# Will this change to a Trainium2 kernel pass its check?

The kernel runs 3 model parts in a row (ditl, santa, persimmon) on the 8 cores of one Trainium2 chip. It is written with Tile and Bass and kept as a source tree under src/, which a build step joins into one file. The check builds it, runs it in the instruction-level simulator with the race detector on, and compares the outputs with a reference. The source before the change passes.

## The change

~~~diff
--- a/src/common/norm.py
+++ b/src/common/norm.py
@@ -1,4 +1,4 @@
-from src.common.types import ADD, MUL, POW, SUB
+from src.common.types import ADD, BF16, MUL, POW, SUB
 def stats(nc, s, x, work, i):
     return s.dve.up(nc.vector.bn_stats(out=work[:, 6 * i : 6 * i + 6], in_=x))
 def normalise(nc, s, out, x, work, groups, eps, minus_half, rows=slice(0, 128)):
@@ -15,11 +15,13 @@
             for i, part in enumerate(x)]
 def chunks(x):
     return [x[:, i : i + 512] for i in range(0, x.shape[1], 512)]
+def places(env, first, n):
+    return [(env.arena.bank(first + 2 * (k // 8) + (k % 8 > 4)).bitcast(BF16)[:, at * 128 : (at + 1) * 128]) for k in range(n) for at in ((k % 8) % 5,)]
 def turn(nc, s, banks, cols, ident, ready):
     for k, (dst, src) in enumerate(zip(banks, cols)):
         if k % 4 == 0:
             nc.tensor.wait_ge(s.dve.sem, ready[k // 4])
         last = nc.tensor.transpose(dst, src, ident)
-        if (k + 1) % 4 == 0:
+        if k % 8 in (4, 7):
             yield s.pe.up(last)
 
--- a/src/ditl/layer.py
+++ b/src/ditl/layer.py
@@ -62,10 +62,10 @@
         attention.run(env, m)
         for g, mix in enumerate((m.mix0, m.mix1)):
             exchange.scatter(cc, 5, m.mixes[:, :, g, :], mix[:], "R p (S i) -> S p R i", wait=g == 1, acquire=m.mixes[:])
-        warm.up(env, 6, 7)
+        warm.up(env, 4, 7)
         mod.columns(env, m, 1, 1)
         mod.gate(env, m, 0, 0)
-        warm.up(env, 4, 7)
+        warm.up(env, 8, 7)
 def feed_forward_half(env, load_next):
     m = env.ditl
     out.run(env, m)
--- a/src/ditl/ln.py
+++ b/src/ditl/ln.py
@@ -1,17 +1,17 @@
 from src.common import norm
 from src.common.section import section
-from src.common.types import ACT, ADD, BF16, MUL
+from src.common.types import ACT, ADD, MUL
 from src.ditl import config as cfg
 def turned(env, m, s, x):
     nc, c = env.nc, env.consts
     ready = norm.normalise(nc, s, m.xn[:], norm.chunks(x), m.work, 2, cfg.EPS, c.minus_half)
-    banks = [env.arena.bank(2 + k // 4).bitcast(BF16)[:, (k % 4) * 128 : (k % 4 + 1) * 128] for k in range(8)]
+    banks = norm.places(env, 2, 8)
     return banks, list(norm.turn(nc, s, banks, [m.xn[:, k * 128 : (k + 1) * 128] for k in range(8)], c.ident[:], ready))
 def modulated(env, m, s, out, banks, first):
     nc = env.nc
     for k in range(8):
         shift, scale = (m.cols[:, i + k : i + k + 1] for i in (first, first + 8))
-        if k < 4:
+        if k < 5:
             s.dve.up(nc.vector.tensor_scalar(out=out[:, k, :], in0=banks[k], scalar1=scale, scalar2=shift, op0=MUL, op1=ADD))
         else:
             s.act.up(nc.scalar.activation(out[:, k, :], banks[k], ACT.Identity, bias=shift, scale=scale))
--- a/src/persimmon/keys.py
+++ b/src/persimmon/keys.py
@@ -1,20 +1,23 @@
 from src.common.groups import Groups
 from src.common.section import section
 from src.common.types import BF16
-def turn(env, m, j, banks=(0, 1, 2, 3)):
-    nc, a, c, kr = env.nc, env.arena, env.consts, env.stream.get(f"c_k{j}")
-    with section(env, f"c_keys{j}", j % 2) as s:
+def turn(env, m, banks=(0, 1, 2, 3)):
+    nc, a, c = env.nc, env.arena, env.consts
+    with section(env, "c_keys") as s:
         groups = Groups(env, s, banks)
-        for n in range(4):
+        for n in range(12):
+            kr = env.stream.get(f"c_k{n // 4}")
+            pair = kr[:, 2 * (n % 4) : 2 * (n % 4) + 2, :]
             def matmuls(bank):
                 for i in range(8):
-                    src = kr[:, 2 * n + i // 4, (i % 4) * 128 : (i % 4 + 1) * 128]
-                    last = nc.tensor.transpose(bank.bitcast(BF16)[:, i * 128 : (i + 1) * 128], src, c.ident[:])
+                    last = nc.tensor.transpose(bank.bitcast(BF16)[:, i * 128 : (i + 1) * 128], pair[:, i // 4, (i % 4) * 128 : (i % 4 + 1) * 128], c.ident[:])
                 return last
-            eng, up, copy = ((nc.vector, s.dve, nc.vector.tensor_copy), (nc.scalar, s.act, nc.scalar.copy))[n % 2]
-            out = kr[:, 2 * n : 2 * n + 2, :].rearrange("p g f -> p (g f)")
-            groups.run(matmuls, (eng, up, lambda bank: [copy(out, bank.bitcast(BF16))]))
-        s.free(s.pe, kr, c.ident, *a.banks(*banks))
-        s.free(s.dve, kr, *a.banks(*banks))
-        s.free(s.act, kr, *a.banks(*banks))
+            eng, up, copy = ((nc.vector, s.dve, nc.vector.tensor_copy), (nc.scalar, s.act, nc.scalar.copy))[n % 2 and n < 11]
+            groups.run(matmuls, (eng, up, lambda bank: [copy(pair.rearrange("p g f -> p (g f)"), bank.bitcast(BF16))]))
+            if n % 4 == 3:
+                for up in (s.pe, s.dve, s.act):
+                    s.free(up, kr)
+        s.free(s.pe, c.ident, *a.banks(*banks))
+        s.free(s.dve, *a.banks(*banks))
+        s.free(s.act, *a.banks(*banks))
 
--- a/src/persimmon/layer.py
+++ b/src/persimmon/layer.py
@@ -5,8 +5,8 @@
     m = env.persimmon = env.arena.table("c", plan.TABLE)
     prepare.load(env, m)
     prepare.coefficients(env, m)
-def turn_keys(env, part):
-    keys.turn(env, env.persimmon, part)
+def turn_keys(env):
+    keys.turn(env, env.persimmon)
 def load_projection(env, i):
     weights.projection(env, i)
 def load_values(env, js):
--- a/src/santa/layer.py
+++ b/src/santa/layer.py
@@ -38,17 +38,15 @@
         attention.run(env, m)
         for g, mix in ((1, m.mix1), (0, m.mix0)):
             exchange.scatter(cc, 3, m.mixes[:, :, :, 64 * g : 64 * g + 48], mix[:], "R p h (S i) -> S p R h i", wait=g == 0, acquire=m.mixes[:])
-    warm.up(env, 20, 3)
+    warm.up(env, 32, 3)
     at = {name: env.pack_b.at[name][0] for name in env.pack_b.at}
     with tc.collective(replica_groups=ALL, shared_outs=[env.y0_all[:, :, :], m.h2s1[:]], sems=2) as cc:
         ditl.finish(env, cc, 1)
         out.run(env, m, x, (at["g_m"], at["b_m"]))
         exchange.gather(cc, 0, m.h2s1[:], m.h2[:, 1], "R p k i -> S p R k i")
     env.b_up = at["b_up"]
-    out.add_bias(env, m)
-    for j in range(3):
-        persimmon.turn_keys(env, j)
-    warm.up(env, 14, 7)
+    persimmon.turn_keys(env)
+    warm.up(env, 4, 7)
 def down(env, cc, slot, g, nb):
     m = env.santa
     part = ffn.down(env, m, g, nb)
@@ -70,6 +68,8 @@
         for part in range(4):
             ffn.up(env, m, 1, part, env.b_up, hold_pool=part == 0)
             stream.pause()
+            if part == 1:
+                out.add_bias(env, m)
             if part == 0:
                 exchange.gather(cc, 6, m.h2s0[:], m.h2[:, 0], "R p k i -> S p R k i")
         ditl.store(env, (0,))
--- a/src/santa/ln.py
+++ b/src/santa/ln.py
@@ -10,12 +10,12 @@
         for i in range(2):
             norm.stats(nc, s, x[:, i * 512 : (i + 1) * 512], m.work, i)
         ready = norm.normalise(nc, s, m.xn[:], norm.chunks(x), m.work, 2, cfg.EPS, c.minus_half)[-1]
-        banks = [a.bank(k // 4).bitcast(BF16)[:, (k % 4) * 128 : (k % 4 + 1) * 128] for k in range(8)]
+        banks = norm.places(env, 0, 8)
         one, two = norm.turn(nc, s, banks, [m.xn[:, k:1024:8] for k in range(8)], c.ident[:], [ready] * 2)
-        for eng, up, n, lo, copy in ((nc.vector, s.dve, one, 0, nc.vector.tensor_copy), (nc.scalar, s.act, two, 4, nc.scalar.copy)):
+        for i, (eng, up, n, lo, hi, copy) in enumerate(((nc.vector, s.dve, one, 0, 5, nc.vector.tensor_copy), (nc.scalar, s.act, two, 5, 8, nc.scalar.copy))):
             eng.wait_ge(s.pe.sem, n)
-            src = halves(a.bank(lo // 4).bitcast(BF16)[:, 0:512].rearrange("p (k t) -> p k t", k=4))
-            up.up(copy(m.xt[:, :, lo : lo + 4, :], src))
+            src = halves(a.bank(i).bitcast(BF16)[:, 0 : (hi - lo) * 128].rearrange("p (k t) -> p k t", k=hi - lo))
+            up.up(copy(m.xt[:, :, lo:hi, :], src))
         nc.scalar.preload_act_table(ACT.Exp)
         s.free(s.dve, x, m.xn, m.work, m.xt, c.minus_half, *a.banks(0))
         s.free(s.act, m.xt, *a.banks(0))
@@ -24,11 +24,11 @@
 def second(env, m, s, cols):
     nc, c, a = env.nc, env.consts, env.arena
     ready = norm.normalise(nc, s, m.xn2[:], norm.chunks(m.x1), m.work, 4, cfg.EPS, c.minus_half)
-    banks = [a.bank(k // 4).bitcast(BF16)[:, (k % 4) * 128 : (k % 4 + 1) * 128] for k in range(16)]
+    banks = norm.places(env, 0, 16)
     for b, n in enumerate(norm.turn(nc, s, banks, [m.xn2[:, k * 128 : (k + 1) * 128] for k in range(16)], c.ident[:], ready)):
         eng = (nc.vector, nc.scalar)[b % 2]
         eng.wait_ge(s.pe.sem, n)
-        for k in range(4 * b, 4 * b + 4):
+        for k in range(8 * (b // 2) + 5 * (b % 2), 8 * (b // 2) + (5, 8)[b % 2]):
             gain, bias = (m.cols[:, i + k : i + k + 1] for i in cols)
             out, src = m.h2[:, :, k, :], banks[k].rearrange("p (g i) -> p g i", g=2)[:, :, 0:48]
             if b % 2 == 0:
--- a/src/santa/out.py
+++ b/src/santa/out.py
@@ -32,9 +32,12 @@
     with section(env, "b_bd", 0) as s:
         for nb in range(4):
             part = slice(nb * 512, (nb + 1) * 512)
-            last = bias.start(nc, a.bank(4 + nb), c.ones, m.brow, 2 + nb // 2, slice(nb % 2 * 512, (nb % 2 + 1) * 512), stop=True)
+            bank = a.bank(6 + nb % 2)
+            if nb > 1:
+                nc.tensor.wait_ge(s.dve.sem, nb - 1)
+            last = bias.start(nc, bank, c.ones, m.brow, 2 + nb // 2, slice(nb % 2 * 512, (nb % 2 + 1) * 512), stop=True)
             nc.vector.wait_ge(s.pe.sem, s.pe.up(last))
-            s.dve.up(nc.vector.tensor_tensor(out=m.x1[:, part], in0=a.bank(4 + nb), in1=m.x1[:, part], op=ADD))
-        s.free(s.pe, m.brow, c.ones, *a.banks(4, 5, 6, 7))
-        s.free(s.dve, m.x1, *a.banks(4, 5, 6, 7))
+            s.dve.up(nc.vector.tensor_tensor(out=m.x1[:, part], in0=bank, in1=m.x1[:, part], op=ADD))
+        s.free(s.pe, m.brow, c.ones, *a.banks(6, 7))
+        s.free(s.dve, m.x1, *a.banks(6, 7))
 
--- a/src/santa/plan.py
+++ b/src/santa/plan.py
@@ -10,7 +10,7 @@
     "cols": ([128, 44], F32, T + 6688),
     "bias": ([128, 4], F32, T + 6880),
     "work": ([128, 64], F32, A + 8 * KB),
-    "brow": ([128, 1024], BF16, A + 67 * KB),
+    "brow": ([128, 1024], BF16, A),
     "xn": ([128, 1024], BF16, A + 6 * KB),
     "xt": ([128, 2, 8, 48], BF16, A + 40 * KB),
     "xs0": ([128, 8, 8, 48], BF16, A + 12 * KB),
~~~

## Review

The diff moves the tile brow in src/santa/plan.py from offset A + 67 KB to offset A, and it delays out.add_bias in src/santa/layer.py. Which tiles in the plan lie at A and within the 2 KB that brow takes there, and what are their sizes?

~~~text
$ cat -n src/santa/plan.py | sed -n '1,60p'
1	from src.common.types import BF16, F32, KB
2	A = 4 * KB
3	T = A + 196 * KB
4	TABLE = {
5	    "wf": ([128, 8, 512], BF16, A + 44 * KB),
6	    "ga": ([128, 2, 2, 8], BF16, A + 58 * KB + 512),
7	    "ga32": ([128, 2, 2, 8], F32, A + 58 * KB + 576),
8	    "fold": ([128, 2, 256], F32, A + 59 * KB),
9	    "rows": ([44, 128], BF16, A + 96 * KB),
10	    "cols": ([128, 44], F32, T + 6688),
11	    "bias": ([128, 4], F32, T + 6880),
12	    "work": ([128, 64], F32, A + 8 * KB),
13	    "brow": ([128, 1024], BF16, A + 67 * KB),
14	    "xn": ([128, 1024], BF16, A + 6 * KB),
15	    "xt": ([128, 2, 8, 48], BF16, A + 40 * KB),
16	    "xs0": ([128, 8, 8, 48], BF16, A + 12 * KB),
17	    "xs1": ([128, 8, 8, 48], BF16, A + 18 * KB),
18	    "kv": ([128, 2, 96], BF16, A + 42 * KB),
19	    "kvs": ([128, 8, 2, 96], BF16, A + 24 * KB),
20	    "q": ([128, 2, 768], BF16, A + 28 * KB),
21	    "kt": ([128, 768], BF16, A + 31 * KB),
22	    "vt": ([128, 768], BF16, A + 32 * KB + 512),
23	    "v": ([128, 6, 128], BF16, A + 34 * KB),
24	    "mixes": ([128, 8, 2, 128], BF16, A + 36 * KB),
25	    "p": ([128, 3, 768], BF16, A + 44 * KB),
26	    "pt": ([128, 2, 768], BF16, A + 49 * KB),
27	    "mixq": ([128, 2, 128], BF16, A + 52 * KB),
28	    "nm": ([128, 12], F32, A + 52 * KB + 512),
29	    "sums": ([128, 12], F32, A + 52 * KB + 576),
30	    "rec": ([128, 12], F32, A + 52 * KB + 640),
31	    "mix0": ([128, 2, 384], BF16, A + 64 * KB),
32	    "mix1": ([128, 2, 384], BF16, A + 65 * KB + 512),
33	    "x1": ([128, 2048], F32, A + 12 * KB),
34	    "xn2": ([128, 2048], BF16, A + 20 * KB),
35	    "h2": ([128, 2, 16, 48], BF16, A + 24 * KB),
36	    "h2s1": ([128, 8, 16, 48], BF16, A + 40 * KB),
37	    "h2s0": ([128, 8, 16, 48], BF16, A + 52 * KB),
38	    "hid0": ([128, 8, 384], BF16, A + 28 * KB),
39	    "hid1": ([128, 8, 384], BF16, A + 34 * KB),
40	    "part0": ([128, 3, 512], BF16, A + 20 * KB),
41	    "part1": ([128, 3, 512], BF16, A + 23 * KB),
42	    "part2": ([128, 3, 512], BF16, A),
43	    **{f"z{i}": ([128, 3, 512], BF16, A + (64 + 3 * i) * KB) for i in range(4)},
44	    **{f"y{i}": ([128, 512], BF16, A + (4 + i) * KB) for i in range(4)},
45	}
~~~

In src/santa/plan.py brow (line 13, 2 KB after the change) would start at A, where part2 (line 42) also lies, 3 x 512 BF16 = 3 KB; y0 starts at A + 4 KB (line 44). z1 starts at A + 67 KB, brow's old place. Hazards: part2 over brow, and ditl or persimmon tiles at A. In which order does src/santa/layer.py load brow, run add_bias and run down?

~~~text
$ cat -n src/santa/layer.py | sed -n '1,80p'
1	from src.common import exchange, warm
2	from src.common.types import ALL
3	from src.ditl import layer as ditl
4	from src.persimmon import layer as persimmon
5	from src.persimmon import weights as persimmon_weights
6	from src.santa import attention, ffn, fold, ln, out, plan, qkv, weights
7	def load(env):
8	    env.santa = env.arena.table("b", plan.TABLE)
9	    env.pack_b = fold.load(env, env.santa)
10	    env.nc.vector.memset(env.santa.mixes[:], 0.0)
11	def early(env):
12	    nc, m = env.nc, env.santa
13	    env.pack_b.turn(nc, env.arena.bank(3), env.consts.ident)
14	    fold.bias(env, m)
15	    weights.out(env, range(4))
16	def attention_half(env):
17	    tc, m, x = env.tc, env.santa, env.ditl.y
18	    warm.up(env, 6, 7)
19	    ln.first(env, m, x)
20	    env.pack_b.out(env.nc, m.cols[:], "b_q", "b_m")
21	    fold.bias_out(env, m)
22	    with tc.collective(replica_groups=ALL, shared_outs=[m.xs0[:], m.xs1[:], m.kvs[:], m.mixes[:]], sems=4) as cc:
23	        exchange.gather(cc, 0, m.xs1[:], m.xt[:, 1], "R p k i -> S p R k i")
24	        qkv.keys_values(env, m)
25	        exchange.gather(cc, 2, m.kvs[:], m.kv[:], "R p k t -> S p R k t")
26	        exchange.gather(cc, 1, m.xs0[:], m.xt[:, 0], "R p k i -> S p R k i")
27	        env.stream.hold()
28	        weights.out(env, range(4, 8))
29	        weights.up(env, (0, 1))
30	        out.load(env, m)
31	        persimmon.load(env)
32	        env.stream.hold()
33	        weights.up(env, (2, 3))
34	        persimmon_weights.keys(env)
35	        warm.up(env, 12, 3)
36	        qkv.queries(env, m)
37	        qkv.order(env, m)
38	        attention.run(env, m)
39	        for g, mix in ((1, m.mix1), (0, m.mix0)):
40	            exchange.scatter(cc, 3, m.mixes[:, :, :, 64 * g : 64 * g + 48], mix[:], "R p h (S i) -> S p R h i", wait=g == 0, acquire=m.mixes[:])
41	    warm.up(env, 20, 3)
42	    at = {name: env.pack_b.at[name][0] for name in env.pack_b.at}
43	    with tc.collective(replica_groups=ALL, shared_outs=[env.y0_all[:, :, :], m.h2s1[:]], sems=2) as cc:
44	        ditl.finish(env, cc, 1)
45	        out.run(env, m, x, (at["g_m"], at["b_m"]))
46	        exchange.gather(cc, 0, m.h2s1[:], m.h2[:, 1], "R p k i -> S p R k i")
47	    env.b_up = at["b_up"]
48	    out.add_bias(env, m)
49	    for j in range(3):
50	        persimmon.turn_keys(env, j)
51	    warm.up(env, 14, 7)
52	def down(env, cc, slot, g, nb):
53	    m = env.santa
54	    part = ffn.down(env, m, g, nb)
55	    exchange.scatter(cc, slot, getattr(m, f"z{nb}")[:], part[:], "R (S i) t f -> S (R i) t f", i=16)
56	def add_up(env, cc, slot, g, nb, which):
57	    m, dst = env.santa, env.y1[g][nb]
58	    y = ffn.add_up(env, m, g, nb, which, env.persimmon.work if g else None)
59	    exchange.to_core_0(env, cc, slot, [dst[r] for r in range(8)], y, dst)
60	def store(env, g, nb):
61	    cols = slice(nb * 512, (nb + 1) * 512)
62	    with exchange.on_core_0(env):
63	        env.nc.sync.dma_start(out=env.outs[1][384 * g : 384 * g + 384, cols].rearrange("(r i) f -> r i f", i=48), in_=env.y1[g][nb])
64	def block_1(env):
65	    tc, m, stream = env.tc, env.santa, env.stream
66	    stream.hold()
67	    weights.down(env)
68	    landing = [m.h2s0[:], m.z0[:], m.z1[:], m.z2[:], m.z3[:], env.y1[1][0:2]]
69	    with tc.collective(replica_groups=ALL, shared_outs=landing, sems=7) as cc:
70	        for part in range(4):
71	            ffn.up(env, m, 1, part, env.b_up, hold_pool=part == 0)
72	            stream.pause()
73	            if part == 0:
74	                exchange.gather(cc, 6, m.h2s0[:], m.h2[:, 0], "R p k i -> S p R k i")
75	        ditl.store(env, (0,))
76	        for nb in range(4):
77	            down(env, cc, nb, 1, nb)
78	            stream.pause()
79	            if nb == 0:
80	                ditl.store(env, (2,))
~~~

The lines show brow's load (out.load, line 30), out.run (line 45), add_bias (line 48), and then block_1 with landing tiles z0 to z3 (line 68); the change would run add_bias after ffn.up of part 1. That is before down at line 77. How does src/santa/out.py load brow, and which banks and waits do run and add_bias use?

~~~text
$ cat -n src/santa/out.py | sed -n '1,45p'
1	from src.common import bias, norm
2	from src.common.section import section
3	from src.common.types import ADD
4	from src.santa import ln
5	def load(env, m):
6	    halves = [env.ins[name][h : h + 1024] for name in ("santa_b_o", "santa_b_down") for h in (0, 1024)]
7	    bias.load(env.nc.sync, m.brow, halves)
8	def run(env, m, x, cols):
9	    nc, a, c = env.nc, env.arena, env.consts
10	    ws = [env.stream.get(f"b_o{j}") for j in range(8)]
11	    with section(env, "b_out", 1) as s:
12	        for nb in range(4):
13	            bank, part, half = a.bank(4 + nb), slice(nb * 512, (nb + 1) * 512), slice(nb % 2 * 512, (nb % 2 + 1) * 512)
14	            bias.start(nc, bank, c.ones, m.brow, nb // 2, half)
15	            for k in range(16):
16	                last = nc.tensor.matmul(bank, m.mixes[:, k // 2, k % 2, :], ws[k // 2][:, k % 2, part], start=False, stop=k == 15)
17	                if nb + k == 0:
18	                    env.stream.go(nc.tensor)
19	            nc.vector.wait_ge(s.pe.sem, s.pe.up(last))
20	            n = s.dve.up(nc.vector.tensor_tensor(out=m.x1[:, part], in0=bank, in1=x[:, half], op=ADD))
21	            nc.vector.wait_ge(s.dve.sem, n)
22	            norm.stats(nc, s, m.x1[:, part], m.work, nb)
23	        s.free(s.pe, *ws, m.mixes, m.brow, c.ones, *a.banks(4, 5, 6, 7))
24	        s.free(s.dve, x, *a.banks(4, 5, 6, 7))
25	        ln.second(env, m, s, cols)
26	        s.free(s.pe, m.xn2, c.ident, *a.banks(0, 2))
27	        s.free(s.dve, m.x1, m.xn2, m.work, m.cols, m.h2, *a.banks(0, 2))
28	        s.free(s.act, m.h2, m.cols, *a.banks(0, 2))
29	        s.free(s.pool, m.work, c.minus_half)
30	def add_bias(env, m):
31	    nc, a, c = env.nc, env.arena, env.consts
32	    with section(env, "b_bd", 0) as s:
33	        for nb in range(4):
34	            part = slice(nb * 512, (nb + 1) * 512)
35	            last = bias.start(nc, a.bank(4 + nb), c.ones, m.brow, 2 + nb // 2, slice(nb % 2 * 512, (nb % 2 + 1) * 512), stop=True)
36	            nc.vector.wait_ge(s.pe.sem, s.pe.up(last))
37	            s.dve.up(nc.vector.tensor_tensor(out=m.x1[:, part], in0=a.bank(4 + nb), in1=m.x1[:, part], op=ADD))
38	        s.free(s.pe, m.brow, c.ones, *a.banks(4, 5, 6, 7))
39	        s.free(s.dve, m.x1, *a.banks(4, 5, 6, 7))
~~~

The same diff moves brow to A in src/santa/plan.py and reuses PSUM banks 6 and 7 in add_bias of src/santa/out.py. Ordering may rest on the arena and on section and stream. Which plan lines in src/ place tiles at A with no offset or low offsets, or define A itself?

~~~text
$ grep -rnE ', (A|A \+ [0-3] \* KB.*|A \+ 512)\)|^A = |^[A-Z] = .*KB' src
src/ditl/plan.py:2:A = 4 * KB
src/ditl/plan.py:4:    "x": ([128, 1024], BF16, A),
src/ditl/plan.py:5:    "x1": ([128, 1024], F32, A + 2 * KB),
src/santa/plan.py:2:A = 4 * KB
src/santa/plan.py:3:T = A + 196 * KB
src/santa/plan.py:42:    "part2": ([128, 3, 512], BF16, A),
src/persimmon/plan.py:2:A = 4 * KB
src/persimmon/plan.py:3:T = A + 196 * KB
src/persimmon/plan.py:8:    "t": ([128, 768], F32, A),
src/persimmon/plan.py:9:    "qkv": ([48, 3, 4, 64], F32, A),
src/persimmon/plan.py:10:    "qd": ([48, 4, 2, 64], BF16, A + 3 * KB),
src/persimmon/plan.py:20:    "ys": ([48, 8, 256], BF16, A),
~~~

In src/santa/out.py brow is read by run (line 14) and add_bias (line 35). The grep shows ditl x (src/ditl/plan.py line 4, 2 KB at A) and persimmon t, qkv and ys also at A. persimmon.load follows out.load in src/santa/layer.py (lines 30 and 31). How large are the persimmon tiles at A, and what does the rest of its plan hold?

~~~text
$ cat -n src/persimmon/plan.py | sed -n '1,40p'
1	from src.common.types import BF16, F32, KB
2	A = 4 * KB
3	T = A + 196 * KB
4	TABLE = {
5	    "xn": ([128, 2048], BF16, A + 34 * KB),
6	    "h": ([128, 16, 48], BF16, A + 38 * KB),
7	    "hs": ([128, 16, 48], BF16, A + 40 * KB),
8	    "t": ([128, 768], F32, A),
9	    "qkv": ([48, 3, 4, 64], F32, A),
10	    "qd": ([48, 4, 2, 64], BF16, A + 3 * KB),
11	    "v": ([48, 4, 64], BF16, A + 39 * KB + 512),
12	    "rot": ([48, 2, 4, 64], F32, A + 26 * KB),
13	    "t2": ([48, 2, 4, 64], F32, A + 10 * KB),
14	    "sel": ([128, 192, 8], F32, A + 40 * KB),
15	    "px": ([128, 24, 9, 8], BF16, A + 46 * KB),
16	    "rec": ([128, 192], F32, A + 50 * KB),
17	    "u": ([128, 192], BF16, A + 51 * KB),
18	    "vp": ([64, 192], F32, A + 34 * KB),
19	    "mixes": ([128, 8, 2, 48], BF16, A + 36 * KB + 512),
20	    "ys": ([48, 8, 256], BF16, A),
21	    "bias": ([48, 3, 256], BF16, T),
22	    "base": ([48, 256], F32, T + 1536),
23	    "xr": ([48, 256], BF16, T + 2560),
24	    "bo": ([48, 256], BF16, T + 3072),
25	    "y": ([48, 256], BF16, T + 2560),
26	    "qm": ([128, 24, 2, 8], BF16, T + 4096),
27	    "s9": ([128, 24, 9], F32, T + 4864),
28	    "p9": ([128, 24, 9], BF16, T + 5728),
29	    "e9": ([128, 24, 9], F32, A + 34 * KB + 768),
30	    "small": ([128, 4, 32], F32, A + 35 * KB + 608),
31	    "mix": ([128, 2, 48], BF16, A + 9 * KB + 256),
32	    "gb": ([128, 2, 16], BF16, A + 9 * KB + 448),
33	    "gains": ([48, 2, 64], BF16, A + 9 * KB + 512),
34	    "angle": ([48, 2, 16], BF16, A + 9 * KB + 768),
35	    "cf": ([48, 2, 64], F32, T + 3584),
36	    "sf": ([48, 2, 32], F32, A + 8 * KB + 512),
37	    "work": ([128, 32], F32, A + 8 * KB + 768),
38	    "ss": ([48, 24], F32, A + 9 * KB),
39	    "newc": ([48, 2, 4, 16], F32, T + 6176),
40	}
~~~

Persimmon t, qkv and ys and ditl x share A with the moved brow. The order of their uses against out.load, out.run and add_bias decides the hazard. Where in src/ are ditl x and brow named, and where are section and arena defined?

~~~text
$ grep -rnE 'm\.(t|qkv|qd|ys|x|brow)\b|part2|part\{|"part|def (section|free|table|hold|pause|go|load|coefficients|add_bias|run|turn|get|up|banks|bank|block_[0-9]|finish)\b|^class ' src
src/ditl/layer.py:11:        (nc.sync, nc.scalar)[i % 2].dma_start(out=m.x[p : p + n, :], in_=rows)
src/ditl/layer.py:82:def finish(env, cc, slot):
src/ditl/plan.py:16:    "part0": ([16, 128], BF16, A + 9 * KB + 288),
src/ditl/plan.py:17:    "part1": ([32, 128], BF16, A + 9 * KB + 544),
src/ditl/mod.py:5:def load(env, m):
src/ditl/ln.py:22:            norm.stats(nc, s, m.x[:, i * 512 : (i + 1) * 512], m.work, i)
src/ditl/ln.py:23:        banks, _ = turned(env, m, s, m.x)
src/ditl/ln.py:24:        s.free(s.dve, m.x, m.xn, m.work, c.minus_half)
src/ditl/attention.py:25:    def turn(t):
src/ditl/attention.py:52:def run(env, m):
src/ditl/weights.py:16:def up(env, js):
src/ditl/ffn.py:6:def up(env, m):
src/ditl/ffn.py:30:            bias.start(nc, a.bank(nb), c.ones, m.brow, 2, slice(nb * 512, (nb + 1) * 512))
src/ditl/ffn.py:40:        s.free(s.pe, m.hid, m.brow, c.ones, *a.banks(0, 1))
src/ditl/qkv.py:4:def load(env, m):
src/ditl/qkv.py:5:    bias.load(env.nc.gpsimd, m.brow, [env.ins[name][:] for name in ("ditl_b_v", "ditl_b_o", "ditl_b_down")])
src/ditl/qkv.py:41:            bias.start(nc, ps, c.ones, m.brow, 0, cols)
src/ditl/qkv.py:47:        s.free(s.pe, m.h, m.brow, c.ones, *ws, *a.banks(6, 7))
src/ditl/out.py:13:def run(env, m):
src/ditl/out.py:19:            bias.start(nc, a.bank(nb), c.ones, m.brow, 1, cols)
src/ditl/out.py:25:            residual(env, m, s, m.x1, m.x, nb, a.bank(nb), m.gate0)
src/ditl/out.py:27:        s.free(s.pe, *ws, m.mixes, m.brow, c.ones, *a.banks(0))
src/ditl/out.py:28:        s.free(s.dve, m.tmp, m.x, m.x1, m.gate0, m.work, *a.banks(0))
src/ditl/pipeline.py:3:class Unit:
src/ditl/pipeline.py:7:class Pipeline:
src/ditl/pipeline.py:27:    def turn(self, unit, k):
src/ditl/pipeline.py:41:    def run(self, units):
src/schedule.py:4:def run(env):
src/common/norm.py:18:def turn(nc, s, banks, cols, ident, ready):
src/common/warm.py:2:def up(env, n, bank, which=0):
src/common/bias.py:1:def load(eng, rows, vectors):
src/common/section.py:3:class Count:
src/common/section.py:6:    def up(self, inst, by=1):
src/common/section.py:10:class Section:
src/common/section.py:15:    def free(self, count, *tensors, at=None):
src/common/section.py:18:def section(env, name, which=0):
src/common/arena.py:4:class Arena:
src/common/arena.py:18:    def table(self, layer, rows):
src/common/arena.py:23:    def bank(self, i, n=1):
src/common/arena.py:25:    def banks(self, *which):
(101 lines in all)
~~~

persimmon t, qkv (3 KB) lie over brow at A, ditl x too; out.load is ahead of persimmon.load. Where in src/ are norm.turn, part2, turn_keys and add_bias used, and where are persimmon, santa and ditl called?

~~~text
$ grep -rnE 'norm\.turn|turned\(|ln\.modulated|modulated\(|\bpart2|f"part|m\.t\[|m\.t\b|turn_keys|add_bias|persimmon\.[a-z_]+\(|santa\.[a-z_0-9]+\(|ditl\.[a-z_0-9]+\(|m\.ys' src
src/ditl/layer.py:46:            qkv.turned(env, m, name, own, 48 + 8 * i, i)
src/ditl/ln.py:5:def turned(env, m, s, x):
src/ditl/ln.py:9:    return banks, list(norm.turn(nc, s, banks, [m.xn[:, k * 128 : (k + 1) * 128] for k in range(8)], c.ident[:], ready))
src/ditl/ln.py:10:def modulated(env, m, s, out, banks, first):
src/ditl/ln.py:23:        banks, _ = turned(env, m, s, m.x)
src/ditl/ln.py:30:        modulated(env, m, s, m.h, banks, cfg.C_SHIFT1)
src/ditl/ln.py:35:    banks, (a, b) = turned(env, m, s, m.x1)
src/ditl/ln.py:38:    modulated(env, m, s, m.h2, banks, cfg.C_SHIFT2)
src/ditl/qkv.py:12:def turned(env, m, name, out, first, which):
src/schedule.py:5:    ditl.attention_half(env)
src/schedule.py:6:    ditl.feed_forward_half(env, santa.load)
src/schedule.py:7:    santa.early(env)
src/schedule.py:8:    santa.attention_half(env)
src/schedule.py:9:    santa.block_1(env)
src/schedule.py:10:    santa.block_0(env)
src/santa/layer.py:31:        persimmon.load(env)
src/santa/layer.py:44:        ditl.finish(env, cc, 1)
src/santa/layer.py:48:    out.add_bias(env, m)
src/santa/layer.py:50:        persimmon.turn_keys(env, j)
src/santa/layer.py:75:        ditl.store(env, (0,))
src/santa/layer.py:80:                ditl.store(env, (2,))
src/santa/layer.py:82:                persimmon.load_projection(env, nb - 1)
src/santa/layer.py:90:        ditl.store(env, (1, 3))
src/santa/layer.py:95:        persimmon.load_values(env, (0,))
src/santa/layer.py:96:        persimmon.norm(env)
src/santa/layer.py:97:        persimmon.share(env, cc, 0, 5)
src/santa/layer.py:102:        persimmon.project(env)
src/santa/layer.py:103:        persimmon.load_values(env, (1, 2))
src/santa/layer.py:104:        persimmon.rotate(env)
src/santa/layer.py:107:        persimmon.load_output(env)
src/santa/layer.py:113:        persimmon.score(env)
src/santa/layer.py:118:        persimmon.weigh(env)
src/santa/layer.py:119:        persimmon.mix(env, cc, 0)
src/santa/layer.py:125:        persimmon.output(env, cc, 1)
src/santa/layer.py:129:        persimmon.finish(env)
src/santa/plan.py:42:    "part2": ([128, 3, 512], BF16, A),
src/santa/ln.py:14:        one, two = norm.turn(nc, s, banks, [m.xn[:, k:1024:8] for k in range(8)], c.ident[:], [ready] * 2)
src/santa/ln.py:28:    for b, n in enumerate(norm.turn(nc, s, banks, [m.xn2[:, k * 128 : (k + 1) * 128] for k in range(16)], c.ident[:], ready)):
src/santa/ffn.py:30:    part = (m.part0, m.part1, m.part2, m.part0)[nb] if g else (m.part0, m.part1)[nb % 2]
src/santa/out.py:30:def add_bias(env, m):
(44 lines in all)
~~~

The last grep was cut at 40 of 44 lines, and the users of section, arena and Groups remain open. What do the definitions in src/common/arena.py contain?

~~~text
$ grep -rnE '^ *(def|class|return|self|with|for|if|nc|eng|yield|tile|t|last|count|up|sem|inst|env|tc|bank|while|else|out|base|a)\b' src/common/arena.py
4:class Arena:
5:    def __init__(self, nc, stack):
6:        self.nc = nc
7:        self.base = -(-nc.sbuf_base // 32) * 32
8:        self.slab = stack.enter_context(nc.sbuf_tensor("slab", [P, SLAB // 4], F32))
11:        self.psum = [pairs[0], pairs[0], pairs[1], pairs[1], *(nc.alloc_psum_tensor(f"bank{i}", [P, 1, BANK], F32) for i in range(4, 8))]
12:    def place(self, name, shape, dtype, at):
14:        for d in shape[1:]:
17:        return self.nc.alloc_sbuf_tensor_at(name, list(shape), dtype, offset=self.base + at)
18:    def table(self, layer, rows):
19:        out = Table()
20:        for name, (shape, dtype, at) in rows.items():
22:        return out
23:    def bank(self, i, n=1):
24:        return self.psum[i][:, :, :] if n == 2 else self.psum[i][:, i % 2 if i < 4 else 0, :]
25:    def banks(self, *which):
26:        return list({id(self.psum[i]): self.psum[i] for i in which}.values())
27:class Table:
~~~

norm.turn is called in ditl/ln.py and santa/ln.py in the shown lines, while lines 41 to 44 of 44 were cut. Banks 0 and 1 are one PSUM tensor, likewise 2 and 3 (arena.py line 11). Which other callers of norm.turn, uses of persimmon t and placings of y0_all, y1 and stream slots exist in src/?

~~~text
$ grep -rnE 'y0_all *=|y1 *=|\.y = |place\(|alloc_sbuf|[^a-z]turn\(nc, s|m\.t\[|m\.qkv\[|m\.ys\[|"y[01]?"|"hid|, A \+ [0-9] \* KB\)|tmp\"|sem_clear|wait_for|tile_critical|release|def (start|get|hold|pause|go)\b' src
src/ditl/layer.py:5:def start(env):
src/ditl/plan.py:5:    "x1": ([128, 1024], F32, A + 2 * KB),
src/ditl/plan.py:6:    "xn": ([128, 1024], BF16, A + 6 * KB),
src/ditl/plan.py:7:    "work": ([128, 64], F32, A + 8 * KB),
src/ditl/plan.py:18:    "y": ([128, 1024], BF16, A + 10 * KB),
src/ditl/plan.py:20:    "hid": ([128, 32, 128], BF16, A + 28 * KB),
src/ditl/plan.py:38:    "tmp": ([128, 1024], F32, A + 80 * KB),
src/ditl/ln.py:9:    return banks, list(norm.turn(nc, s, banks, [m.xn[:, k * 128 : (k + 1) * 128] for k in range(8)], c.ident[:], ready))
src/common/norm.py:18:def turn(nc, s, banks, cols, ident, ready):
src/common/bias.py:4:def start(nc, bank, ones, rows, i, cols, stop=False):
src/common/section.py:21:    with env.tc.tile_critical(name=name, done=done):
src/common/arena.py:12:    def place(self, name, shape, dtype, at):
src/common/arena.py:17:        return self.nc.alloc_sbuf_tensor_at(name, list(shape), dtype, offset=self.base + at)
src/common/arena.py:21:            setattr(out, name, self.place(f"{layer}_{name}", shape, dtype, at))
src/common/stream.py:12:    def hold(self):
src/common/stream.py:14:    def pause(self):
src/common/stream.py:17:        with self.env.tc.tile_critical(name="pause", done={(self.paused, 1): []}):
src/common/stream.py:20:    def go(self, engine):
src/common/stream.py:25:        t = self.env.arena.place(f"w_{name}", shape, BF16, at)
src/common/stream.py:27:        with self.env.tc.tile_critical(name=f"load_{name}", done=done):
src/common/stream.py:36:    def get(self, name):
src/common/env.py:8:        self.y0_all = self.nc.dram_tensor("y0_all", [8, 128, 1024], BF16)
src/common/env.py:9:        self.y1 = [self.nc.dram_tensor(f"y1_{g}", [4, 8, 48, 512], BF16) for g in range(2)]
src/santa/plan.py:12:    "work": ([128, 64], F32, A + 8 * KB),
src/santa/plan.py:14:    "xn": ([128, 1024], BF16, A + 6 * KB),
src/santa/plan.py:38:    "hid0": ([128, 8, 384], BF16, A + 28 * KB),
src/santa/plan.py:39:    "hid1": ([128, 8, 384], BF16, A + 34 * KB),
src/santa/ln.py:14:        one, two = norm.turn(nc, s, banks, [m.xn[:, k:1024:8] for k in range(8)], c.ident[:], [ready] * 2)
src/santa/ln.py:28:    for b, n in enumerate(norm.turn(nc, s, banks, [m.xn2[:, k * 128 : (k + 1) * 128] for k in range(16)], c.ident[:], ready)):
src/persimmon/proj.py:18:                dst = m.qkv[:, first : first + rows].rearrange("p i h d -> p (i h d)")
src/persimmon/layer.py:31:    turns.place(env, m)
src/persimmon/layer.py:41:    exchange.to_core_0(env, cc, slot, [m.ys[:, r, :] for r in range(8)], m.y[:], m.ys[:])
src/persimmon/plan.py:10:    "qd": ([48, 4, 2, 64], BF16, A + 3 * KB),
src/persimmon/plan.py:25:    "y": ([48, 256], BF16, T + 2560),
src/persimmon/plan.py:38:    "ss": ([48, 24], F32, A + 9 * KB),
src/persimmon/ln.py:16:        t = m.t[:].rearrange("p (k t) -> p k t", k=16)
src/persimmon/rotate.py:6:    v, rot, t2 = m.qkv[:, 0:2], m.rot[:], m.t2[:]
src/persimmon/rotate.py:31:        s.dve.up(nc.vector.tensor_copy(m.v[:], m.qkv[:, 2]))
src/persimmon/rotate.py:34:def place(env, m):
src/build.py:20:    return SRC.parent / (module.replace(".", "/") + ".py")
(45 lines in all)
~~~

Before the change brow lay at A + 67 KB, in the z1 landing tile of block_1. Which PSUM banks, section numbers and tiles does src/santa/ffn.py use in up and down, and does x1 or part2 get read or written before add_bias?

~~~text
$ cat -n src/santa/ffn.py | sed -n '1,70p'
1	from src.common.groups import Groups
2	from src.common.section import section
3	from src.common.types import ACT, ADD
4	from src.santa import config as cfg
5	def up(env, m, g, part, bias, hold_pool=False):
6	    nc, a, h2s, hid = env.nc, env.arena, (m.h2s0, m.h2s1)[g], (m.hid0, m.hid1)[g]
7	    ws = [env.stream.get(f"b_up{j}") for j in range(4)]
8	    with section(env, f"b_up{g}{part}", part % 2) as s:
9	        groups = Groups(env, s, (4, 5))
10	        for n in (2 * part, 2 * part + 1):
11	            def matmuls(bank):
12	                for k in range(cfg.KT):
13	                    last = nc.tensor.matmul(bank[:, 0:384], ws[k // 4][:, k % 4, n * 128 : (n + 1) * 128], h2s[:, :, k, :], start=k == 0, stop=k == cfg.KT - 1)
14	                return last
15	            out = hid[:, n, :].rearrange("p (t s i) -> p s t i", t=3, s=8)
16	            gelu = lambda bank: [nc.scalar.activation(out, bank[:, 0:384].rearrange("p (s t i) -> p s t i", s=8, t=3), ACT.Gelu_apprx_tanh, bias=m.cols[:, bias + n : bias + n + 1])]
17	            groups.run(matmuls, (nc.scalar, s.act, gelu))
18	            if hold_pool and n == 0:
19	                nc.gpsimd.wait_ge(s.pe.sem, s.pe.n)
20	                env.stream.go(nc.tensor)
21	            s.free(s.pe, a.psum[4 + n % 2])
22	            s.free(s.act, a.psum[4 + n % 2])
23	        if g == 0 and part == 3:
24	            nc.scalar.preload_act_table(ACT.Exp)
25	        env.stream.go(nc.tensor)
26	        s.free(s.pe, h2s, *ws)
27	        s.free(s.act, hid, m.cols)
28	def down(env, m, g, nb):
29	    nc, a, hid = env.nc, env.arena, (m.hid0, m.hid1)[g]
30	    part = (m.part0, m.part1, m.part2, m.part0)[nb] if g else (m.part0, m.part1)[nb % 2]
31	    ws = [env.stream.get(f"b_down{j}") for j in range(4)]
32	    with section(env, f"b_down{g}{nb}", nb % 2) as s:
33	        groups = Groups(env, s, (6, 7) if nb % 2 == 0 else (7, 6))
34	        for t in range(3):
35	            def matmuls(bank):
36	                for k in range(cfg.HID):
37	                    last = nc.tensor.matmul(bank, hid[:, k, t * 128 : (t + 1) * 128], ws[k // 2][:, k % 2, nb * 512 : (nb + 1) * 512], start=k == 0, stop=k == cfg.HID - 1)
38	                return last
39	            groups.run(matmuls, (nc.scalar, s.act, lambda bank: [nc.scalar.copy(part[:, t, :], bank)]))
40	            s.free(s.pe, a.psum[groups.banks[t % 2]])
41	            s.free(s.act, a.psum[groups.banks[t % 2]])
42	        env.stream.go(nc.tensor)
43	        s.free(s.pe, hid, *ws)
44	        s.free(s.act, part)
45	    return part
46	def add_up(env, m, g, nb, which, stats=None):
47	    nc, a, fold, rows = env.nc, env.arena, env.consts.fold, slice(64 * g, 64 * g + 48)
48	    z, ps, cols = getattr(m, f"z{nb}"), env.arena.bank(4 + nb % 2), slice(nb * 512, (nb + 1) * 512)
49	    y = getattr(m, f"y{nb}")
50	    with section(env, f"b_sum{g}{nb}", which) as s:
51	        for t in range(3):
52	            last = nc.tensor.matmul(ps[rows], fold[:, t, :], z[:, t, :], start=t == 0, stop=t == 2)
53	        nc.vector.wait_ge(s.pe.sem, s.pe.up(last))
54	        n = s.dve.up(nc.vector.tensor_tensor(out=y[rows], in0=ps[rows], in1=m.x1[rows, cols], op=ADD))
55	        if stats is not None:
56	            nc.vector.wait_ge(s.dve.sem, n)
57	            s.dve.up(nc.vector.bn_stats(out=stats[rows, 6 * nb : 6 * nb + 6], in_=y[rows]))
58	            s.free(s.dve, stats)
59	        s.free(s.pe, z, fold, *a.banks(4 + nb % 2))
60	        s.free(s.dve, y, m.x1, *a.banks(4 + nb % 2))
61	    return y[rows]
~~~

ffn.up uses banks 4 and 5 (line 9) and down writes part2 at nb 2 (line 30), after add_bias; ffn.down calls stream.get for b_down0 to b_down3 at each nb. The printed rows show no norm.turn caller in persimmon. Section numbers: b_bd keeps 0, beside b_up10 0, b_up11 1, b_up12 0, and c_keys takes 0. What does src/common/section.py do with shared semaphores and frees?

~~~text
$ cat -n src/common/section.py | sed -n '1,50p'
1	from contextlib import contextmanager
2	ENGINES = ("pe", "act", "dve", "pool", "sp")
3	class Count:
4	    def __init__(self, sem):
5	        self.sem, self.n = sem, 0
6	    def up(self, inst, by=1):
7	        inst.then_inc(self.sem, by)
8	        self.n += by
9	        return self.n
10	class Section:
11	    def __init__(self, sems, done):
12	        self.done = done
13	        for name, sem in zip(ENGINES, sems):
14	            setattr(self, name, Count(sem))
15	    def free(self, count, *tensors, at=None):
16	        self.done.setdefault((count.sem, count.n if at is None else at), []).extend(t[:] for t in tensors)
17	@contextmanager
18	def section(env, name, which=0):
19	    done = {}
20	    s = Section(env.sems[which], done)
21	    with env.tc.tile_critical(name=name, done=done):
22	        yield s
23	        for e in ENGINES:
24	            c = getattr(s, e)
25	            if c.n:
26	                done.setdefault((c.sem, c.n), [])
~~~

section.py (lines 18 to 26) opens one tile_critical per section with env.sems[which], and counts from 0 each time; the lines do not show who resets the semaphores, which stays open. Where are stream slots placed against A and each other (c_k0 to c_k2), and which counts do the split banks of src/ditl/ln.py wait for?

~~~text
$ grep -rnE 'stream\.(load|start|put|fetch|add|take)\(|^[^"{]*[0-9] \* KB|, at=|pe\.sem, [ab]\)|self\.(tiles|loaded|w|got)\b|SLOT|range_clear|def get|return self|"c_k|tile_critical' src
src/ditl/plan.py:2:A = 4 * KB
src/ditl/ln.py:36:    nc.vector.wait_ge(s.pe.sem, a)
src/ditl/ln.py:37:    nc.scalar.wait_ge(s.pe.sem, b)
src/ditl/weights.py:4:    env.stream.load(f"a_mod{part}", [128, cols.stop - cols.start], lambda t: [(t[:], env.ins["ditl_w_mod"][:, cols])], slot=part)
src/ditl/weights.py:7:        env.stream.load(f"a_{name}{j}", [128, 4, 1024], lambda t, j=j: [(t[:], tiled(env.ins[f"ditl_w_{name}"], 4 * j, 4))], slot=slots[j])
src/ditl/weights.py:19:        env.stream.load(f"a_up{j}", [128, 8, 512], lambda t, part=part: [(t[:], tiled(env.ins["ditl_w_up"], 0, 8, part))], slot=(10, 11, 0, 1, 2, 3, 4, 5)[j])
src/ditl/pipeline.py:11:        self.tiles = self.copied = 0
src/ditl/pipeline.py:14:        return self.env.arena.bank(6 + k % 2)
src/ditl/pipeline.py:52:                b = self.tiles % 2
src/ditl/pipeline.py:53:                self.tiles += 1
src/common/section.py:9:        return self.n
src/common/section.py:15:    def free(self, count, *tensors, at=None):
src/common/section.py:21:    with env.tc.tile_critical(name=name, done=done):
src/common/arena.py:2:SLAB = 207 * KB
src/common/arena.py:17:        return self.nc.alloc_sbuf_tensor_at(name, list(shape), dtype, offset=self.base + at)
src/common/arena.py:24:        return self.psum[i][:, :, :] if n == 2 else self.psum[i][:, i % 2 if i < 4 else 0, :]
src/common/stream.py:2:SLOT = 8 * KB
src/common/stream.py:3:SLOTS = 12
src/common/stream.py:4:RING = 104 * KB
src/common/stream.py:5:CACHE = 80 * KB
src/common/stream.py:9:        self.sems = [env.tc.alloc_semaphore(f"slot{i}") for i in range(SLOTS + 3)]
src/common/stream.py:17:        with self.env.tc.tile_critical(name="pause", done={(self.paused, 1): []}):
src/common/stream.py:24:        at = RING + slot * SLOT if slot < SLOTS else CACHE + (slot - SLOTS) * SLOT
src/common/stream.py:27:        with self.env.tc.tile_critical(name=f"load_{name}", done=done):
src/common/stream.py:36:    def get(self, name):
src/common/stream.py:37:        return self.loads[name]
src/santa/plan.py:2:A = 4 * KB
src/santa/plan.py:3:T = A + 196 * KB
src/santa/weights.py:8:        env.stream.load(f"b_o{j}", [128, 2, 2048], lambda t, j=j: [(t[:], tiled(env.ins["santa_w_o"], 2 * j, 2))], slot=4 + j)
src/santa/weights.py:11:        env.stream.load(f"b_up{j}", [128, 4, 1024], lambda t, j=j: [(t[:], tiled(env.ins["santa_w_up"], 4 * j, 4))], slot=j)
src/santa/weights.py:14:        env.stream.load(f"b_down{j}", [128, 2, 2048], lambda t, j=j: [(t[:], tiled(env.ins["santa_w_down"], 2 * j, 2))], slot=4 + j)
src/persimmon/plan.py:2:A = 4 * KB
src/persimmon/plan.py:3:T = A + 196 * KB
src/persimmon/weights.py:4:        env.stream.load(f"c_k{j}", [128, 8, 512], lambda t, j=j: [(t[:], w[:, 8 * j : 8 * j + 8, :])], slot=12 + j)
src/persimmon/weights.py:8:        env.stream.load(f"c_v{j}", [128, 8, 512], lambda t, j=j: [(t[:], w[:, 8 * j : 8 * j + 8, :])], slot=8 + j)
src/persimmon/weights.py:11:    env.stream.load(f"c_w{n}", [128, 16, 256], lambda t: [(t[:], env.ins[f"persimmon_w_{n}"].rearrange("(p k) c -> p k c", k=16))], slot=9 + i)
src/persimmon/weights.py:13:    env.stream.load("c_o", [128, 16, 256], lambda t: [(t[:], env.ins["persimmon_w_o"].rearrange("(k p) c -> p k c", p=128))], slot=11)
src/persimmon/scores.py:8:            kr, bank = env.stream.get(f"c_k{j}"), a.bank(j)
src/persimmon/keys.py:5:    nc, a, c, kr = env.nc, env.arena, env.consts, env.stream.get(f"c_k{j}")
src/persimmon/keys.py:6:    with section(env, f"c_keys{j}", j % 2) as s:
(41 lines in all)
~~~

The last grep showed stream slots at 80 KB and above, c_k0 to c_k2 in three separate slots 12 to 14, and ditl/ln.py lines 36 and 37 waiting for a on vector and b on scalar. Not shown: who resets env.sems between sections, the body of Groups, and the norm.turn callers beyond the cut rows. Does the changed kernel pass the check?

## Verdict

1. The change moves brow, delays add_bias into block_1, merges three key sections and splits eight transposes 5 and 3 over two banks. 2. Memory: brow takes 2 KB at A. ditl x takes the same 2 KB and ditl x1 starts at A + 2 KB; ditl/out.py line 28 frees x. santa part2 is written at nb 2 of ffn.down (ffn.py line 30), after add_bias. Persimmon t is used in persimmon/ln.py, likely called from block_0. The old place would have met z1 at A + 67 KB. 3. PSUM: ffn.up uses 4 and 5, down and the new add_bias 6 and 7. At nb 2 and 3 PE waits for DVE counts 1 and 2, the adds that read the reused banks. m.x1 is next read in add_up, whose call order after down is likely. 4. Split: counts rise at k 4 and 7, two per eight; a covers k below 5 on vector and b the others on scalar (ditl/ln.py lines 36 and 37), and santa/ln.py uses the same limits. Five transposes take 1280 bytes of a 2 KB bank. 5. Keys: c_k0 to c_k2 lie in slots 12 to 14, and each is freed at the counts reached after its fourth group. Bank reuse rests on Groups, unread, so it stays open. 6. Section semaphores: counts start at 0; the reset was not read and stays open, though each section still uses one set. The section reset weighs most; the likely outcome is a pass.

Forecast: passes.

## The check

~~~text
tile_stack_ditl_santa_persimmon.py: 50 modules, 1743 lines
Relative error of output 0 in the simulator: 2.339e-03
Relative error of output 1 in the simulator: 4.615e-03
Relative error of output 2 in the simulator: 4.877e-03
1 passed
~~~

## What the pass rests on

The changed kernel passed with three printed errors below 5e-03; the result does not show which guard matters. In the changed add_bias, banks 6 and 7 each serve two column parts, and the PE wait on the DVE count is the order seen between the read and the next write. Does taking this wait away make the race detector object?

In add_bias of src/santa/out.py the bias matmul of nb 2 writes bank 6 again, which the vector add of nb 0 reads, and nb 3 does the same with bank 7 and nb 1. The PE wait on s.dve.sem for nb - 1 orders each read before the new write. The vector engine waits for PE, but in the lines of the loop nothing else makes PE wait for the vector engine. Without the wait, the write at nb 2 and the add of nb 0 are unordered, and the kernel should fail with a RaceCondition on PSUM bank 6.

~~~diff
--- a/src/santa/out.py
+++ b/src/santa/out.py
@@ -33,8 +33,6 @@
         for nb in range(4):
             part = slice(nb * 512, (nb + 1) * 512)
             bank = a.bank(6 + nb % 2)
-            if nb > 1:
-                nc.tensor.wait_ge(s.dve.sem, nb - 1)
             last = bias.start(nc, bank, c.ones, m.brow, 2 + nb // 2, slice(nb % 2 * 512, (nb % 2 + 1) * 512), stop=True)
             nc.vector.wait_ge(s.pe.sem, s.pe.up(last))
             s.dve.up(nc.vector.tensor_tensor(out=m.x1[:, part], in0=bank, in1=m.x1[:, part], op=ADD))
~~~

The build should succeed, and the run should end with a data race: the race detector likely raises RaceCondition for a PSUM bank of section b_bd, likely bank 6, between the PE write at nb 2 and the vector read at nb 0.

~~~text
tile_stack_ditl_santa_persimmon.py: 50 modules, 1741 lines
E   concourse.bass_interp.WorkerRaceCondition: Worker process crashed during simulation: 1 (exit code 1), 2 (exit code 1), 3 (exit code 1), 4 (exit code 1), 5 (exit code 1), 6 (exit code 1), 7 (exit code 1), 8 (exit code 1)
E   Worker 1 raised bass_rust.PsumBankConflict: PSUM bank conflict (core 0): PE WRITE(bank6) and the earlier PE WRITE(bank6) both use PSUM bank 6, partitions 0-31, and nothing orders them: the earlier instruction is PE instruction #1397 and engine PE is only synchronized with PE instructions through #1364. PSUM collision: two Tensor Engine matmuls from different row tiles (stationary operands at SBUF partitions 64 and 96, tiling mode 32x128) write the same PSUM bank quadrant (partitions 0-127 and 0-127) without ordering. The PE array runs different row tiles of one tiling mode concurrently; on trn2 this is NRT error 1004 (PSUM_COLLISION) at 4 or more fp32 columns per matmul and silently wrong sums at 1-2 columns. Order the two with a semaphore wait, or put them on different banks. (neuron-cc's scheduler fences such pairs, in a pass concourse does not run; Tile serializes the accesses to each PSUM bank.)
E   Prior Instruction I-3117 :  PE Matmult out=[dt.float32@bank6_set:[[512, 128], [1, 512]]] in=[dt.bfloat16@timed_kernel/b_brow_1271_set+65536:[[1024, 1], [1, 512]], dt.bfloat16@timed_kernel/const_ones_169_set+8192:[[128, 1], [1, 128]]] start_tensor_calc=True stop_tensor_calc=True tile_size=(32, 128) tile_position=(64, 0)  update:S[pe0]++1 layer=timed_kernel
E   Current Instruction I-3123 :  PE Matmult out=[dt.float32@bank6_set:[[512, 128], [1, 512]]] in=[dt.bfloat16@timed_kernel/b_brow_1271_set+98304:[[1024, 1], [1, 512]], dt.bfloat16@timed_kernel/const_ones_169_set+12288:[[128, 1], [1, 128]]] start_tensor_calc=True stop_tensor_calc=True tile_size=(32, 128) tile_position=(96, 0)  update:S[pe0]++1 layer=timed_kernel
E   Prior WRITE AP: PhysicalAccessPattern(ap=[[512, 128], [1, 512]], offset=0, dtype=dt.float32, dynamic_ap_info=None, memref='bank6', memsetref='bank6_set', shape_register=None, bass_ap=None)
E   Current WRITE AP: PhysicalAccessPattern(ap=[[512, 128], [1, 512]], offset=0, dtype=dt.float32, dynamic_ap_info=None, memref='bank6', memsetref='bank6_set', shape_register=None, bass_ap=None)
E   Prior Instruction Traceback:
E     File "test_sim_stack_ditl_santa_persimmon.py", line 1161, in test_tile_stack_ditl_santa_persimmon
E       _rtest()
E     File "test_sim_stack_ditl_santa_persimmon.py", line 867, in test_tile_stack_ditl_santa_persimmon
E       _ret = tile_stack_ditl_santa_persimmon_kernel(tc, ins, outs)
E     File "src/main.py:23, in tile_stack_ditl_santa_persimmon_kernel
E       schedule__run(env)
E     File "src/schedule.py:9, in schedule__run
E       santa_layer__block_1(env)
E     File "src/santa/layer.py:72, in santa_layer__block_1
E       santa_out__add_bias(env, m)
E     File "src/santa/out.py:36, in santa_out__add_bias
E       last = common_bias__start(nc, bank, c.ones, m.brow, 2 + nb // 2, slice(nb % 2 * 512, (nb % 2 + 1) * 512), stop=True)
E     File "src/common/bias.py:6, in common_bias__start
E       return nc.tensor.matmul(bank, ones[p, 0 : bank.shape[0]], rows[p, cols], start=True, stop=stop)
E   Current Instruction Traceback:
E     File "test_sim_stack_ditl_santa_persimmon.py", line 1161, in test_tile_stack_ditl_santa_persimmon
E       _rtest()
E     File "test_sim_stack_ditl_santa_persimmon.py", line 867, in test_tile_stack_ditl_santa_persimmon
E       _ret = tile_stack_ditl_santa_persimmon_kernel(tc, ins, outs)
E     File "src/main.py:23, in tile_stack_ditl_santa_persimmon_kernel
E       schedule__run(env)
E     File "src/schedule.py:9, in schedule__run
E       santa_layer__block_1(env)
E     File "src/santa/layer.py:72, in santa_layer__block_1
E       santa_out__add_bias(env, m)
E     File "src/santa/out.py:36, in santa_out__add_bias
E       last = common_bias__start(nc, bank, c.ones, m.brow, 2 + nb // 2, slice(nb % 2 * 512, (nb % 2 + 1) * 512), stop=True)
E     File "src/common/bias.py:6, in common_bias__start
E       return nc.tensor.matmul(bank, ones[p, 0 : bank.shape[0]], rows[p, cols], start=True, stop=stop)
E   (The other workers' errors are in this exception's `raised`, and on stderr.)
1 failed
~~~

## Why

In src/santa/out.py, the changed add_bias writes banks 6 and 7 twice each. At nb 2 and 3, PE waits until s.dve.sem reaches nb - 1; the add of nb - 2, which itself waited for its matmul, is then done. With this wait the kernel passed; without it the run failed on bank 6. The runs do not isolate brow's move, the delay of add_bias, the merged key section or the 5 and 3 split.

The forecast was a report on PE's write and the vector read. The printed PsumBankConflict names two PE writes, with stationary operands at partitions 64 and 96.

In add_bias, the matmuls from these two row tiles passed in separate banks before the change and in shared banks with the wait between them, and failed in a shared bank without it.

Read before the verdict: src/santa/plan.py:1-60, src/santa/layer.py:1-80, src/santa/out.py:1-45, src/persimmon/plan.py:1-40, src/santa/ffn.py:1-70, src/common/section.py:1-50.
